# Will this change to a Trainium2 kernel pass its check?

The kernel runs 3 model parts in a row (unet, mamba780, pythia1b) on the 8 cores of one Trainium2 chip. It is written with Tile and Bass and kept as a source tree under src/, which a build step joins into one file. The check builds it, runs it in the instruction-level simulator with the race detector on, and compares the outputs with a reference. The source before the change passes.

## The change

~~~diff
--- a/src/pythia/attn.py
+++ b/src/pythia/attn.py
@@ -4,21 +4,17 @@
 def project(kit, n, ready):
     nc, m, s = kit.nc, kit.m, kit.s
     v, pe = nc.vector, nc.tensor
-    outs = (("pq", kit.ps[5][:, 0:256]), ("pk", kit.ps[5][:, 256:512]), ("pv", kit.ps[6][:, 0:256]))
+    halves = ((kit.ps[5], 0, 512), (kit.ps[6][:, 0:256], 512, 768))
     for load in range(QKV, QKV + 3):
         pe.wait_ge(s.ring[load % 8], 16 * (load // 8 + 1))
     pe.wait_ge(s.par[4], 16 * PARAM_LOADS)
     for t in range(16):
         pe.wait_ge(s.dve, ready - 15 + t)
         g = slice(32 * (t % 4), 32 * (t % 4) + 32)
-        for i, (w, ps) in enumerate(outs):
-            if w != "pk":
-                pe.matmul(ps[g], m["hA"][:, t], m[w][:, t], start=t < 4, stop=False, skip_group_check=True)
-            else:
-                pe.matmul(ps[g], m["hA"][:, t], m[w][:, t], start=False, stop=False, skip_group_check=True)
-    for i, (w, ps) in enumerate(outs):
-        row = m["brow"][:, 256 * i : 256 * i + 256]
-        mm = pe.matmul(ps[0:32], m["ones"][0:1, 0:32], row, start=False, stop=True, skip_group_check=True)
+        for ps, a, b in halves:
+            pe.matmul(ps[g], m["hA"][:, t], m["pqkv"][:, t, a:b], start=t < 4, stop=t >= 12 and t % 4 != 0)
+    for ps, a, b in halves:
+        mm = pe.matmul(ps[0:32], m["ones"][0:1, 0:32], m["brow"][:, a:b], start=False, stop=True)
     mm.then_inc(s.pe)
     qk = kit.ps[5].rearrange("p (i e) -> p i e", i=2)
     lo, hi = qk[:, :, 0:32], qk[:, :, 32:64]
--- a/src/pythia/ffn.py
+++ b/src/pythia/ffn.py
@@ -23,7 +23,7 @@
     nc.tensor.wait_ge(s.act, act)
     nc.tensor.wait_ge(s.dve, dve)
     for k in range(8):
-        mm = nc.tensor.matmul(ps[:, 32 * k : 32 * k + 32], m["upS"][:, k::8], m["sel4b"], start=True, stop=True)
+        mm = nc.tensor.matmul(ps[:, 32 * k : 32 * k + 32], m["upS"][:, 128 * k : 128 * k + 128], m["sel4b"], start=True, stop=True)
     mm.then_inc(s.pe)
     bias = m["pp"][:, BU : BU + 8].unsqueeze(2).to_broadcast([128, 8, 32])
     nc.vector.wait_ge(s.pe, n.pe + 1)
@@ -58,10 +58,10 @@
         engine = (nc.vector, nc.scalar)[k % 2]
         engine.wait_ge(s.pe, n.pe + 1)
         (nc.scalar.copy(out, kit.ps[bank]).then_inc(s.act) if k % 2 else nc.vector.tensor_copy(out, kit.ps[bank]).then_inc(s.dve))
-    pe.wait_ge(s.act, n.act + 2)
-    pe.wait_ge(s.dve, n.dve + 2)
     for c in range(16):
-        mm = pe.matmul(kit.ps[4][:, 32 * c : 32 * c + 32], m["dsb"][:, c::16], m["sel4b"], start=True, stop=True)
+        if c % 4 == 0:
+            pe.wait_ge(*((s.act, n.act + c // 8 + 1) if c // 4 % 2 else (s.dve, n.dve + c // 8 + 1)))
+        mm = pe.matmul(kit.ps[4][:, 32 * c : 32 * c + 32], m["dsb"][:, 128 * c : 128 * c + 128], m["sel4b"], start=True, stop=True)
     mm.then_inc(s.pe)
     nc.vector.wait_ge(s.pe, n.pe + 2)
     nc.vector.tensor_copy(m["part"], kit.ps[4].rearrange("p (c t) -> p c t", c=16)[:, :, FIRST:]).then_inc(s.dve)
--- a/src/pythia/final.py
+++ b/src/pythia/final.py
@@ -8,7 +8,8 @@
     g.wait_ge(s.dve, n.dve)
     exchange.send(kit, 0, m["GP"], m["part"].rearrange("p c t -> p (c t)"))
     ps = kit.ps[5][:, 0:384].rearrange("p (c t) -> p c t", c=16)
-    pe.matmul(ps, m["identb"], m["xs"][:, :, FIRST:], start=True, stop=False)
+    for lo, hi in ((0, 12), (12, 16)):
+        pe.matmul(ps[:, lo:hi], m["identb"], m["xs"][:, lo % 12 : lo % 12 + hi - lo, FIRST:], start=lo == 0, stop=False)
     pe.wait_ge(s.recv[0], 128)
     for r in range(8):
         mm = pe.matmul(kit.ps[5][:, 0:384], m["identb"], m["GP"][:, r], start=False, stop=r == 7)
@@ -21,9 +22,8 @@
             mm = pe.transpose(kit.psb((6, 0)[half])[0:24, 128 * k : 128 * k + 128], m["fin"][:, 8 * half + k], m["identb"])
         mm.then_inc(s.pe)
     v.wait_ge(s.pe, n.pe + 2)
-    dealt = m["orow"].rearrange("q (p t) -> q t p", t=16)
-    v.tensor_copy(dealt[:, 0:8], kit.psb(6)[0:24].rearrange("q (t p) -> q t p", t=8)).then_inc(s.dve)
+    v.tensor_copy(m["orow"][:, 0:1024], kit.psb(6)[0:24]).then_inc(s.dve)
     nc.scalar.wait_ge(s.pe, n.pe + 3)
-    nc.scalar.copy(dealt[:, 8:16], kit.psb(0)[0:24].rearrange("q (t p) -> q t p", t=8)).then_inc(s.act)
+    nc.scalar.copy(m["orow"][:, 1024:2048], kit.psb(0)[0:24]).then_inc(s.act)
     return n._replace(pe=n.pe + 3, act=n.act + 1, dve=n.dve + 2, sent=n.sent + 16)
 
--- a/src/pythia/norm.py
+++ b/src/pythia/norm.py
@@ -1,24 +1,30 @@
+from src.common import params
 from src.common.kit import ALU
 from src.pythia.config import BA, BD, BM, BO, EPS, GA, GM
 from src.pythia.weights import PARAM_LOADS
 R = slice(96, 128)
-def setup(kit, n):
+def setup(kit, n, bank):
     nc, m, s = kit.nc, kit.m, kit.s
-    nc.vector.wait_ge(s.par[4], 16 * PARAM_LOADS)
+    nc.tensor.wait_ge(s.par[4], 16 * PARAM_LOADS)
+    nc.tensor.wait_ge(s.dve, n.dve)
+    nc.tensor.wait_ge(s.act, n.act)
+    params.turn(kit, m["prows"][0:104], kit.psb(bank)[:, 0:104]).then_inc(s.pe)
+    nc.vector.wait_ge(s.pe, n.pe + 1)
+    nc.vector.tensor_copy(m["pp"][:, 0:104], kit.psb(bank)[:, 0:104]).then_inc(s.dve)
+    nc.vector.wait_ge(s.dve, n.dve + 1)
     nc.vector.tensor_tensor(m["bsum"], m["pp"][:, BO : BO + 16], m["pp"][:, BD : BD + 16], ALU.add).then_inc(s.dve)
-    return n._replace(dve=n.dve + 1)
+    return n._replace(pe=n.pe + 1, dve=n.dve + 2)
 def run(kit, n):
     nc, m, s = kit.nc, kit.m, kit.s
     v, pe = nc.vector, nc.tensor
     x, st = m["Z2"].rearrange("p r c -> p (r c)")[R], m["lst"][R]
     for engine in (v, pe):
         engine.wait_ge(s.recv[5], 64)
-    raw = kit.psb(3)[:, 0:512]
+    raw = kit.psb(3)[:, 0:384]
     pe.wait_ge(s.dve, n.dve)
     pe.wait_ge(s.act, n.act)
-    for t in range(16):
-        pe.transpose(raw[0:96, 32 * t : 32 * t + 32], x[:, t::16], m["identb"][R, R])
-        mm = pe.transpose(raw[96:128, 32 * t : 32 * t + 32], x[:, t:512:16], m["identb"][R, R])
+    for t in range(12):
+        mm = pe.transpose(raw[:, 32 * t : 32 * t + 32], x[:, 128 * t : 128 * t + 128], m["identb"][R, R])
     mm.then_inc(s.pe)
     nc.scalar.wait_ge(s.pe, n.pe + 1)
     nc.scalar.copy(m["xs"], raw.rearrange("p (t k) -> p t k", k=32)).then_inc(s.act)
@@ -43,13 +49,13 @@
     mm.then_inc(s.pe)
     v.wait_ge(s.act, n.act + 1)
     v.wait_ge(s.pe, n.pe + 2)
-    v.tensor_tensor(m["xh"], m["xs"], rows[:, 0:1].to_broadcast([128, 16, 32]), ALU.subtract).then_inc(s.dve)
+    v.tensor_tensor(m["xh"], m["xs"], rows[:, 0:1].to_broadcast([128, 12, 32]), ALU.subtract).then_inc(s.dve)
     v.wait_ge(s.dve, n.dve + 7)
-    v.tensor_tensor(m["xh"], m["xh"], rows[:, 1:2].to_broadcast([128, 16, 32]), ALU.mult).then_inc(s.dve)
+    v.tensor_tensor(m["xh"], m["xh"], rows[:, 1:2].to_broadcast([128, 12, 32]), ALU.mult).then_inc(s.dve)
     v.wait_ge(s.dve, n.dve + 8)
     for name, gain, shift in (("hA", GA, BA), ("hM", GM, BM)):
         for t in range(16):
             g, b = (m["pp"][:, i + t : i + t + 1] for i in (gain, shift))
-            v.tensor_scalar(m[name][:, t], m["xh"][:, t], g, b, ALU.mult, ALU.add).then_inc(s.dve)
+            v.tensor_scalar(m[name][:, t], m["xh"][:, t % 12], g, b, ALU.mult, ALU.add).then_inc(s.dve)
     return n._replace(pe=n.pe + 2, act=n.act + 1, dve=n.dve + 40, pool=n.pool + 1)
 
--- a/src/pythia/plan.py
+++ b/src/pythia/plan.py
@@ -4,9 +4,7 @@
 ROWS = [
     ("pK", 86144, (128, 24, 256), BF16, U_IN, U_O),
     ("pV", 98432, (128, 24, 256), BF16, U_IN, P_AT),
-    ("pq", 110720, (128, 16, 256), BF16, U_IN, P_QKV),
-    ("pk", 118912, (128, 16, 256), BF16, U_IN, P_QKV),
-    ("pv", 127104, (128, 16, 256), BF16, U_IN, P_QKV),
+    ("pqkv", 110720, (128, 16, 768), BF16, U_IN, P_QKV),
     ("pup", 135296, (128, 16, 1024), BF16, U_IN, P_FF),
     ("KT", 15360, (128, 24, 2, 128), BF16, U_O, P_AT),
     ("pwo", 86144, (128, 2, 2048), BF16, M_SSD, P_FF),
@@ -14,11 +12,12 @@
     ("pdA", 51200, (128, 2, 2048), BF16, M_SSD, P_FF),
     ("pdC", 60608, (128, 2, 2048), BF16, M_SSD, P_FF),
     ("pdD", 110720, (128, 3, 2048), BF16, P_AT, P_FF),
+    ("prows", C, (128, 128), BF16, U_IN, P_LN),
     ("brow", C + 256, (1, 768), BF16, U_IN, P_QKV),
     ("cs", C + 1792, (128, 2, 32), BF16, U_IN, P_QKV),
-    ("pp", C + 1920, (128, 104), BF16, U_IN, P_END),
-    ("xh", 3072, (128, 16, 32), F32, P_LN, P_LN),
-    ("xs", 39936, (128, 16, 32), BF16, P_LN, P_END),
+    ("pp", C + 1920, (128, 112), F32, U_O, P_END),
+    ("xh", 3072, (128, 12, 32), F32, P_LN, P_LN),
+    ("xs", 192704, (128, 12, 32), BF16, P_LN, P_END),
     ("hA", 68800, (128, 16, 32), BF16, P_LN, P_QKV),
     ("hM", 69824, (128, 16, 32), BF16, P_LN, P_FF),
     ("lst", 211968, (128, 32), F32, P_LN, P_LN),
@@ -27,10 +26,10 @@
     ("qT", 4608, (128, 2, 32), BF16, P_QKV, P_AT),
     ("s32", 4736, (128, 32), F32, P_QKV, P_AT),
     ("prod", 4864, (128, 2, 32), F32, P_QKV, P_AT),
-    ("qkvT", 192704, (128, 6, 32), F32, P_QKV, P_AT),
-    ("pTb", 71392, (128, 32), BF16, P_AT, P_AT),
-    ("mixT", 71456, (128, 2, 32), BF16, P_AT, P_FF),
-    ("sx", 71584, (32, 8), F32, P_AT, P_AT),
+    ("qkvT", 39936, (128, 6, 32), F32, P_QKV, P_AT),
+    ("pTb", 40704, (128, 32), BF16, P_AT, P_AT),
+    ("mixT", 40768, (128, 2, 32), BF16, P_AT, P_FF),
+    ("sx", 40896, (32, 8), F32, P_AT, P_AT),
     ("sall", 70848, (32, 132), F32, P_AT, P_AT),
     ("pr", 68800, (32, 132), F32, P_AT, P_AT),
     ("upS", T, (128, 1024), BF16, P_QKV, P_FF),
--- a/src/pythia/weights.py
+++ b/src/pythia/weights.py
@@ -1,29 +1,28 @@
-from src.common import stream
+from src.common import params, stream
 from src.pythia.config import PARAMS, QKV
 def cache(kit, name, at):
     src = kit.ins["pythia1b_" + {"pK": "k_past", "pV": "v_past"}[name]]
     return stream.issue(kit, at, [(kit.m[name], src.rearrange("b one r e -> r (b one) e"))])
-def dealt(tensor):
-    return tensor.rearrange("(p t) c -> p t c", p=128)
 def first(kit):
     m, ins = kit.m, kit.ins
-    at = stream.issue(kit, QKV, [(m["p" + n], dealt(ins["pythia1b_w_" + n])) for n in "qkv"])
-    src = dealt(ins["pythia1b_w_up"])
+    loads = [(m["pqkv"][:, :, 256 * i : 256 * i + 256], stream.rows(ins["pythia1b_w_" + n])) for i, n in enumerate("qkv")]
+    at = stream.issue(kit, QKV, loads)
+    src = stream.rows(ins["pythia1b_w_up"])
     return stream.issue(kit, at, [(m["pup"][:, 4 * i : 4 * i + 4], src[:, 4 * i : 4 * i + 4]) for i in range(4)])
 def rest(kit, name, at):
     m, ins = kit.m, kit.ins
-    down = dealt(ins["pythia1b_w_down"])
+    down = stream.rows(ins["pythia1b_w_down"])
     src = {"pwo": stream.rows(ins["pythia1b_w_o"]), "pdA": down[:, 0:2], "pdB": down[:, 2:3], "pdC": down[:, 3:5], "pdD": down[:, 5:8]}
     return stream.issue(kit, at, [(m[name], src[name])])
 PARAM_LOADS = len(PARAMS) + 5
 def parameters(kit):
     nc, m, ins = kit.nc, kit.m, kit.ins
-    loads, at = [], 0
+    q, sem, at = nc.scalar, kit.s.par[4], 0
     for name, k in PARAMS:
-        loads.append((m["pp"][:, at : at + k], ins["pythia1b_" + name].rearrange("(p t) -> p t", t=k)))
+        params.load_rows(kit, q, sem, m["prows"], at, ins["pythia1b_" + name])
         at += k
-    loads += [(m["brow"][:, 256 * i : 256 * i + 256], ins["pythia1b_b_" + n].unsqueeze(0)) for i, n in enumerate("qkv")]
-    loads += [(m["cs"][:, i], ins["pythia1b_" + n].rearrange("a k -> (a k)").partition_broadcast(128)) for i, n in enumerate(("cos", "sin"))]
-    for dst, src in loads:
-        nc.scalar.dma_start(out=dst, in_=src).then_inc(kit.s.par[4], 16)
+    for i, name in enumerate("qkv"):
+        q.dma_start(out=m["brow"][:, 256 * i : 256 * i + 256], in_=ins["pythia1b_b_" + name].unsqueeze(0)).then_inc(sem, 16)
+    for i, name in enumerate(("cos", "sin")):
+        q.dma_start(out=m["cs"][:, i], in_=ins["pythia1b_" + name].rearrange("a k -> (a k)").partition_broadcast(128)).then_inc(sem, 16)
 
--- a/src/schedule.py
+++ b/src/schedule.py
@@ -16,8 +16,9 @@
     recv = kit.s.recv
     weights.convs(kit)
     stream.hold(kit, recv[2], 64)
-    weights.projections(kit)
+    weights.projections(kit, "kq")
     stream.hold(kit, recv[2], 112)
+    weights.projections(kit, "v")
     at = mamba_weights.run(kit)
     pythia_weights.cache(kit, "pK", at)
     stream.hold(kit, recv[5], 48)
@@ -27,10 +28,8 @@
     n = consts.build(kit, n)
     early_loads(kit)
     n = intake.run(kit, n)
-    mamba_weights.params(kit)
-    n = conv.first(kit, n)
-    pythia_weights.parameters(kit)
-    n = conv.second(kit, n)
+    n = conv.first(kit, n, mamba_weights.params)
+    n = conv.second(kit, n, pythia_weights.parameters)
     n = attn.run(kit, n)
     n = cache.turn(kit, n, range(3), (2, 6))
     n = output.run(kit, n)
@@ -49,7 +48,7 @@
     with kit.tc.tile_critical(name="all", done=done):
         n = unet(kit, N())
         turned = n.pe
-        n = norm.setup(kit, n)
+        n = norm.setup(kit, n, 4)
         n = prenorm.setup(kit, n)
         pe.warm(kit, 1, 20)
         n = block.project(kit, n)
--- a/src/unet/conv.py
+++ b/src/unet/conv.py
@@ -89,14 +89,15 @@
     g.wait_ge(s.dve, n.dve)
     share.affine(kit, rnd)
     return n._replace(sent=n.sent + (144 if rnd == 2 else 96))
-def first(kit, n):
+def first(kit, n, then):
     n = run(kit, n, 1, "c1", C1, False)
+    then(kit)
     n = share.normalize(kit, n, 1)
     n = share.silu(kit, n, 1)
     kit.nc.gpsimd.wait_ge(kit.s.dve, n.dve)
     exchange.grant(kit, 0, [kit.m["G"]])
     return n
-def second(kit, n):
+def second(kit, n, then):
     nc, m, s = kit.nc, kit.m, kit.s
     n = run(kit, n, 2, "c2", C2, True)
     (_, cut), _ = share.parts(2)
@@ -104,5 +105,6 @@
     nc.scalar.wait_ge(s.dve, n.dve)
     for dst, ps in ((m["x2"][:, 0:cut], banks[0][:, 0:cut]), (m["x2"][:, cut:512], banks[2][:, 0 : 512 - cut]), (m["x2r"], banks[3][0:32])):
         nc.scalar.copy(dst, ps).then_inc(s.act)
+    then(kit)
     return share.normalize(kit, n._replace(act=n.act + 3), 2)
 
--- a/src/unet/weights.py
+++ b/src/unet/weights.py
@@ -1,6 +1,6 @@
 from concourse import bass
 from src.common import stream
-from src.unet.config import C1, C2, HEAD_PARAMS, PARAMS, ROWS, WK, X
+from src.unet.config import C1, C2, HEAD_PARAMS, PARAMS, ROWS, WK, WQ, WV, X
 def begin(kit):
     nc, m, ins, q = kit.nc, kit.m, kit.ins, kit.nc.scalar
     stream.issue(kit, X, [(m["xo"], ins["unet_x"].rearrange("(b p) c -> p b c", p=128))])
@@ -33,11 +33,12 @@
         loads.append((dst[:, 0:8], rows[:, 0:128].rearrange("r x c -> x r c")))
         loads += [(dst[:, 8 + a], rows[:, 128 + 16 * a : 144 + 16 * a]) for a in range(2)]
     return stream.issue(kit, at, loads)
-def projections(kit):
-    kit.core["sync"] = kit.nc.sync.partition_id()
-    at = WK
-    for name in "kqv":
-        at = heads(kit, name, at)
-    src = kit.ins["unet_w_o"].rearrange("(t p) c -> p t c", p=128)
-    return stream.issue(kit, at, [(kit.m["wo"], src)])
+def projections(kit, names):
+    if "sync" not in kit.core:
+        kit.core["sync"] = kit.nc.sync.partition_id()
+    for name in names:
+        at = heads(kit, name, {"k": WK, "q": WQ, "v": WV}[name])
+    if "v" in names:
+        src = kit.ins["unet_w_o"].rearrange("(t p) c -> p t c", p=128)
+        stream.issue(kit, at, [(kit.m["wo"], src)])
 
~~~

## Review

The diff moves xs, qkvT, pTb, mixT and sx to other offsets in src/pythia/plan.py, widens pp to 112 F32 columns, adds prows, and merges pq, pk and pv into pqkv. Which offsets and phase spans do the other rows of that file have, and which of them meet the new places?

~~~text
$ cat -n src/pythia/plan.py | sed -n '1,60p'
1	from src.common.arena import BF16, F32, M_SSD, P_AT, P_END, P_FF, P_LN, P_QKV, U_IN, U_O
2	C = 206848
3	T = 40960
4	ROWS = [
5	    ("pK", 86144, (128, 24, 256), BF16, U_IN, U_O),
6	    ("pV", 98432, (128, 24, 256), BF16, U_IN, P_AT),
7	    ("pq", 110720, (128, 16, 256), BF16, U_IN, P_QKV),
8	    ("pk", 118912, (128, 16, 256), BF16, U_IN, P_QKV),
9	    ("pv", 127104, (128, 16, 256), BF16, U_IN, P_QKV),
10	    ("pup", 135296, (128, 16, 1024), BF16, U_IN, P_FF),
11	    ("KT", 15360, (128, 24, 2, 128), BF16, U_O, P_AT),
12	    ("pwo", 86144, (128, 2, 2048), BF16, M_SSD, P_FF),
13	    ("pdB", 94336, (128, 1, 2048), BF16, M_SSD, P_FF),
14	    ("pdA", 51200, (128, 2, 2048), BF16, M_SSD, P_FF),
15	    ("pdC", 60608, (128, 2, 2048), BF16, M_SSD, P_FF),
16	    ("pdD", 110720, (128, 3, 2048), BF16, P_AT, P_FF),
17	    ("brow", C + 256, (1, 768), BF16, U_IN, P_QKV),
18	    ("cs", C + 1792, (128, 2, 32), BF16, U_IN, P_QKV),
19	    ("pp", C + 1920, (128, 104), BF16, U_IN, P_END),
20	    ("xh", 3072, (128, 16, 32), F32, P_LN, P_LN),
21	    ("xs", 39936, (128, 16, 32), BF16, P_LN, P_END),
22	    ("hA", 68800, (128, 16, 32), BF16, P_LN, P_QKV),
23	    ("hM", 69824, (128, 16, 32), BF16, P_LN, P_FF),
24	    ("lst", 211968, (128, 32), F32, P_LN, P_LN),
25	    ("qkvp", 199616, (128, 3, 256), BF16, P_QKV, P_QKV),
26	    ("rt", 59392, (128, 4, 2, 32), F32, P_QKV, P_QKV),
27	    ("qT", 4608, (128, 2, 32), BF16, P_QKV, P_AT),
28	    ("s32", 4736, (128, 32), F32, P_QKV, P_AT),
29	    ("prod", 4864, (128, 2, 32), F32, P_QKV, P_AT),
30	    ("qkvT", 192704, (128, 6, 32), F32, P_QKV, P_AT),
31	    ("pTb", 71392, (128, 32), BF16, P_AT, P_AT),
32	    ("mixT", 71456, (128, 2, 32), BF16, P_AT, P_FF),
33	    ("sx", 71584, (32, 8), F32, P_AT, P_AT),
34	    ("sall", 70848, (32, 132), F32, P_AT, P_AT),
35	    ("pr", 68800, (32, 132), F32, P_AT, P_AT),
36	    ("upS", T, (128, 1024), BF16, P_QKV, P_FF),
37	    ("dsb", T + 2048, (128, 2048), BF16, P_FF, P_FF),
38	    ("pre", 3072, (128, 8, 32), F32, P_AT, P_FF),
39	    ("hid", 4096, (128, 8, 32), BF16, P_AT, P_FF),
40	    ("part", 59392, (128, 16, 24), BF16, P_END, P_END),
41	    ("fin", 3072, (128, 16, 24), BF16, P_END, P_END),
42	    ("orow", T, (24, 2048), BF16, P_END, P_END),
43	    ("bsum", C + 2368, (128, 16), F32, U_O, P_END),
44	    ("GP", 33792, (128, 8, 384), BF16, P_LN, P_END),
45	]
~~~

In src/pythia/plan.py pp at C + 1920 now ends at C + 1920 + 448 = C + 2368, exactly where bsum starts; GP ends at 33792 + 6144 = 39936, where qkvT now starts. Which rows of other plans lie near 192704, 39936 to 40928 and C = 206848?

~~~text
$ grep -rnE '^ *\("[A-Za-z0-9]+", ([A-Z][A-Z0-9]*( \+ [0-9]+)?|19[0-9]{4}|20[0-9]{4}|21[0-9]{4}|3[0-9]{4}|4[0-9]{4}), \(|^[A-Z]+ = [0-9]{4,}' src
src/mamba/plan.py:2:D = 168064
src/mamba/plan.py:3:S = 5120
src/mamba/plan.py:4:V = 69824
src/mamba/plan.py:5:C = 209312
src/mamba/plan.py:9:    ("mpg", V, (128, 12, 256), BF16, U_IN, M_PROJ),
src/mamba/plan.py:11:    ("G0", 30720, (128, 10, 512), BF16, U_O, M_SSD),
src/mamba/plan.py:12:    ("y0n", D, (128, 4, 1536), BF16, M_SSD, P_END),
src/mamba/plan.py:13:    ("xg", D + 12288, (128, 12, 384), BF16, M_PRE, M_PROJ),
src/mamba/plan.py:14:    ("up", D + 21504, (128, 5, 388), BF16, M_PROJ, M_PROJ),
src/mamba/plan.py:15:    ("uS", D + 25408, (128, 5, 384), BF16, M_PROJ, P_AT),
src/mamba/plan.py:16:    ("sz", D + 29248, (128, 3, 384), BF16, M_PROJ, P_AT),
src/mamba/plan.py:17:    ("rbc", D + 31552, (128, 384), F32, M_PRE, M_PROJ),
src/mamba/plan.py:18:    ("t1", D + 33088, (128, 384), F32, M_SSD, P_AT),
src/mamba/plan.py:19:    ("yb", D + 34624, (128, 384), BF16, M_SSD, P_AT),
src/mamba/plan.py:20:    ("sqb", 40960, (128, 10, 384), BF16, M_PRE, M_PRE),
src/mamba/plan.py:21:    ("dup", D, (128, 384), BF16, M_PRE, M_PRE),
src/mamba/plan.py:25:    ("pm", S, (128, 36), F32, M_PRE, P_AT),
src/mamba/plan.py:26:    ("rst", S + 160, (128, 3), F32, M_PRE, M_PROJ),
src/mamba/plan.py:27:    ("mrs", S + 192, (128, 3, 2), F32, M_OUT, P_AT),
src/mamba/plan.py:31:    ("aneg", S + 320, (128, 6), F32, M_PRE, M_PROJ),
src/mamba/plan.py:32:    ("wts", S + 352, (128, 10), BF16, M_PRE, M_PRE),
src/mamba/plan.py:33:    ("dx", S + 384, (128, 3, 6), F32, M_PROJ, M_PROJ),
src/mamba/plan.py:34:    ("dl", S + 480, (128, 3, 6), F32, M_PROJ, M_PROJ),
src/mamba/plan.py:35:    ("dt", S + 576, (128, 3, 6), F32, M_PROJ, P_AT),
src/mamba/plan.py:36:    ("dA", S + 672, (128, 3, 6), F32, M_PROJ, M_SSD),
src/mamba/plan.py:37:    ("lr", S + 768, (128, 3, 6), F32, M_PROJ, M_SSD),
src/mamba/plan.py:38:    ("nlr", S + 864, (128, 3, 6), F32, M_PROJ, P_AT),
src/mamba/plan.py:39:    ("elr", S + 960, (128, 3, 6), F32, M_PROJ, P_AT),
src/mamba/plan.py:40:    ("dte", S + 1056, (128, 3, 6), F32, M_PROJ, M_SSD),
src/mamba/plan.py:41:    ("ec", S + 1152, (128, 3, 6), F32, M_PROJ, P_AT),
src/mamba/plan.py:42:    ("dAb", C, (128, 2, 18), BF16, M_PROJ, P_AT),
src/mamba/plan.py:43:    ("trib", C + 96, (128, 128), BF16, U_IN, P_AT),
src/mamba/plan.py:44:    ("vT", S + 1312, (128, 3, 384), BF16, M_PROJ, P_AT),
src/mamba/plan.py:45:    ("vdt", S + 3616, (128, 3, 384), BF16, M_PROJ, P_AT),
src/mamba/plan.py:46:    ("vs", S + 5920, (128, 3, 384), BF16, M_PROJ, P_AT),
src/mamba/plan.py:47:    ("fd", S + 8224, (128, 6, 128), BF16, M_PROJ, P_AT),
src/mamba/plan.py:48:    ("lk", 47136, (128, 2, 6, 128), BF16, M_PROJ, P_AT),
src/mamba/plan.py:49:    ("vde", V, (128, 2, 384), BF16, M_SSD, M_SSD),
src/mamba/plan.py:50:    ("pn", V + 1536, (128, 2, 128), BF16, M_SSD, M_SSD),
src/mamba/plan.py:51:    ("gT", V + 2048, (128, 3, 128), BF16, M_SSD, P_AT),
(100 lines in all)
~~~

src/mamba/plan.py puts up at 168064 + 21504 = 189568, so 5 x 388 x 2 = 3880 bytes end at 193448 and cross the new xs at 192704 to 193472; uS begins at 193472. up lives in M_PROJ, xs from P_LN. What order does src/common/arena.py, imported by the plan, give the phases, and does it check overlaps?

~~~text
$ cat -n src/common/arena.py | sed -n '1,60p'
1	from concourse import mybir
2	F32, BF16 = mybir.dt.float32, mybir.dt.bfloat16
3	BASE, TOTAL = 16512, 212800
4	SIZE = {F32: 4, BF16: 2}
5	(U_IN, U_C1, U_C2, U_QKV, U_AT, U_O, M_PRE, M_PROJ, M_SSD, M_OUT, P_LN, P_QKV, P_AT, P_FF, P_END) = range(15)
6	def nbytes(shape, dtype):
7	    n = SIZE[dtype]
8	    for d in shape[1:]:
9	        n *= d
10	    return -(-n // 32) * 32
11	def check(rows):
12	    for i, (name, off, shape, dtype, first, last) in enumerate(rows):
13	        end = off + nbytes(shape, dtype)
14	        assert off % 32 == 0 and end <= TOTAL, (name, off, end)
15	        for other, o, s, d, f, l in rows[:i]:
16	            apart = o >= end or off >= o + nbytes(s, d) or f > last or first > l
17	            assert apart and other != name, f"{name} meets {other}"
18	def place(nc, rows):
19	    check(rows)
20	    nc.alloc_sbuf_tensor("arena", [128, TOTAL], mybir.dt.uint8)
21	    return {n: nc.alloc_sbuf_tensor_at(n, list(s), d, offset=BASE + o)[:] for n, o, s, d, _, _ in rows}
22	def banks(nc):
23	    return [nc.alloc_psum_tensor(f"bank{i}", [128, 512], F32)[:] for i in range(8)]
~~~

src/common/arena.py lines 11-17 assert that no two rows share bytes in overlapping phases; line 5 puts M_PROJ before P_LN, so up and xs pass. Open: PSUM bank 4 in norm.setup, n.pe shifts, new par[4] issue points, group checks, dsb waits, 12 columns in the statistics. What order does src/schedule.py give the calls around turned and norm.setup?

~~~text
$ cat -n src/schedule.py | sed -n '8,76p'
8	from src.pythia import plan as pythia_plan
9	from src.pythia import weights as pythia_weights
10	from src.pythia.config import END, OUT, V
11	from src.unet import attn, conv, intake, output, weights
12	from src.unet import plan as unet_plan
13	GRANTS = 8
14	ROWS = [*consts.ROWS, *unet_plan.ROWS, *mamba_plan.ROWS, *pythia_plan.ROWS]
15	def early_loads(kit):
16	    recv = kit.s.recv
17	    weights.convs(kit)
18	    stream.hold(kit, recv[2], 64)
19	    weights.projections(kit)
20	    stream.hold(kit, recv[2], 112)
21	    at = mamba_weights.run(kit)
22	    pythia_weights.cache(kit, "pK", at)
23	    stream.hold(kit, recv[5], 48)
24	    pythia_weights.cache(kit, "pV", V)
25	    pythia_weights.first(kit)
26	def unet(kit, n):
27	    n = consts.build(kit, n)
28	    early_loads(kit)
29	    n = intake.run(kit, n)
30	    mamba_weights.params(kit)
31	    n = conv.first(kit, n)
32	    pythia_weights.parameters(kit)
33	    n = conv.second(kit, n)
34	    n = attn.run(kit, n)
35	    n = cache.turn(kit, n, range(3), (2, 6))
36	    n = output.run(kit, n)
37	    return cache.turn(kit, n, range(3, 6), (2, 6))
38	def settle(kit, n):
39	    g, s = kit.nc.gpsimd, kit.s
40	    for lane, count in ((6, 64), (5, 64), (7, 16), (0, 128)):
41	        g.wait_ge(s.recv[lane], count)
42	    g.wait_ge(s.sent, n.sent)
43	    g.wait_ge(s.gone, 16 * GRANTS)
44	    for i in range(8):
45	        g.wait_ge(s.ring[i], 16 * ((END - 1 - i) // 8 + 1))
46	    g.sem_inc(s.settled, 1)
47	def run(kit):
48	    s, m, done = kit.s, kit.m, {}
49	    with kit.tc.tile_critical(name="all", done=done):
50	        n = unet(kit, N())
51	        turned = n.pe
52	        n = norm.setup(kit, n)
53	        n = prenorm.setup(kit, n)
54	        pe.warm(kit, 1, 20)
55	        n = block.project(kit, n)
56	        stream.hold(kit, s.pe, turned)
57	        at = pythia_weights.rest(kit, "pwo", OUT)
58	        at = pythia_weights.rest(kit, "pdB", at)
59	        for name, group in (("pdA", 8), ("pdC", 17)):
60	            stream.hold(kit, s.pe, n.pe - proj.PE_END + group)
61	            at = pythia_weights.rest(kit, name, at)
62	        n = block.scan(kit, n)
63	        values = n.pool - 4
64	        rows = n
65	        n, qkv = pythia_block.project(kit, n)
66	        stream.hold(kit, s.pe, qkv.pe)
67	        pythia_weights.rest(kit, "pdD", at)
68	        n = pythia_block.attend(kit, n, qkv, values)
69	        settle(kit, n)
70	        done[s.act, rows.act] = [m["y0n"]]
71	        done[s.pool, rows.pool] = [m["y0n"]]
72	        done[s.act, n.act] = done[s.dve, n.dve] = [m["orow"]]
73	        done[s.pool, n.pool] = []
74	        done[s.settled, 1] = [ap for name, ap in m.items() if name not in ("y0n", "orow")] + kit.ps
75	    handover.store(kit)
76	    for b in range(3):
~~~

src/schedule.py lines 50-53 run norm.setup straight after unet and before prenorm.setup. The changed setup now writes PSUM bank 4 and adds 1 to s.pe and 2 to s.dve. Which banks, counts and waits does src/mamba/prenorm.py, called next on line 53, use?

~~~text
$ cat -n src/mamba/prenorm.py | sed -n '1,60p'
1	from src.common import params
2	from src.common.kit import ACT, ALU
3	from src.mamba.config import EPS, GA, PARAM_ROWS, TP, TV
4	from src.mamba.weights import PARAM_LOADS
5	def setup(kit, n):
6	    nc, m, s = kit.nc, kit.m, kit.s
7	    v = nc.vector
8	    nc.tensor.wait_ge(s.par[2], 16 * PARAM_LOADS)
9	    nc.tensor.wait_ge(s.act, n.act)
10	    nc.tensor.wait_ge(s.dve, n.dve)
11	    params.turn(kit, m["mrows"][0:PARAM_ROWS], kit.psb(7)[:, 0:PARAM_ROWS]).then_inc(s.pe)
12	    nc.scalar.wait_ge(s.par[2], 16 * PARAM_LOADS)
13	    nc.scalar.activation(m["aneg"], m["alog"], ACT.Exp).then_inc(s.act)
14	    for ap, value in ((m["wts"], 1.0), (m["wts"][:, 0:1], 2.0), (m["wts"][0:96, 1:2], 2.0), (m["wts"][0:16, 8:10], 2.0)):
15	        if value != 1.0:
16	            v.wait_ge(s.dve, n.dve + 1)
17	        v.memset(ap, value).then_inc(s.dve)
18	    v.wait_ge(s.pe, n.pe + 1)
19	    v.tensor_copy(m["pm"][:, 0:PARAM_ROWS], kit.psb(7)[:, 0:PARAM_ROWS]).then_inc(s.dve)
20	    v.wait_ge(s.act, n.act + 1)
21	    v.tensor_scalar_mul(m["aneg"], m["aneg"], -1.0).then_inc(s.dve)
22	    v.wait_ge(s.dve, n.dve + 5)
23	    for k in range(5):
24	        for j in range(4):
25	            col = TV + 3 * j + k if k < 3 else TP + 2 * j + k - 3
26	            v.tensor_scalar_mul(m["dg"][:, 4 * k + j], m["identb"], m["pm"][:, col : col + 1]).then_inc(s.dve)
27	    return n._replace(pe=n.pe + 1, act=n.act + 1, dve=n.dve + 26)
28	def run(kit, n):
29	    nc, m, s = kit.nc, kit.m, kit.s
30	    v, a, pe, g = nc.vector, nc.scalar, nc.tensor, nc.gpsimd
31	    x = m["G0"][:, :, 0:384]
32	    for engine in (v, a, g):
33	        engine.wait_ge(s.recv[5], 48)
34	    for i in range(2):
35	        a.dma_start(out=m["dup"][96 + 16 * i : 112 + 16 * i], in_=x[0:16, 8 + i]).then_inc(s.par[3], 16)
36	    g.tensor_copy(m["dup"][0:96], x[0:96, 1]).then_inc(s.pool)
37	    a.activation(m["sqb"][:, 5:10], x[:, 5:10], ACT.Square).then_inc(s.act)
38	    v.tensor_tensor(m["sqb"][:, 0:5], x[:, 0:5], x[:, 0:5], ALU.mult).then_inc(s.dve)
39	    for t in range(12):
40	        if t == 11:
41	            v.wait_ge(s.par[3], 32)
42	            v.wait_ge(s.pool, n.pool + 1)
43	        v.tensor_scalar_mul(m["xg"][:, t], x[:, t % 10] if t < 11 else m["dup"], m["pm"][:, GA + t : GA + t + 1]).then_inc(s.dve)
44	    v.wait_ge(s.sent, n.sent)
45	    v.memset(m["up"][:, :, 0:3], 0.0).then_inc(s.dve)
46	    ss = kit.ps[7][:, 0:3]
47	    for b in range(3):
48	        for t in range(10):
49	            if b == 0 and t in (0, 5):
50	                pe.wait_ge(*((s.act, n.act + 1) if t else (s.dve, n.dve + 1)))
51	            mm = pe.matmul(ss[:, b : b + 1], m["sqb"][:, t, 128 * b : 128 * b + 128], m["wts"][:, t : t + 1], start=t == 0, stop=t == 9)
52	    mm.then_inc(s.pe)
53	    v.wait_ge(s.pe, n.pe + 1)
54	    v.tensor_scalar(m["rst"], ss, 1.0 / 1536.0, EPS, ALU.mult, ALU.add).then_inc(s.dve)
55	    g.wait_ge(s.dve, n.dve + 15)
56	    g.tensor_tensor(m["rst"], m["rst"], m["mhalf"].to_broadcast([128, 3]), ALU.pow).then_inc(s.pool)
57	    return n._replace(pe=n.pe + 1, act=n.act + 1, dve=n.dve + 15, pool=n.pool + 2)
58	def row(kit, n):
59	    nc, m, s = kit.nc, kit.m, kit.s
60	    nc.tensor.wait_ge(s.pool, n.pool)
~~~

src/mamba/prenorm.py lines 9-11 make the tensor engine wait for s.dve at the n.dve that the new setup returns, before bank 7 is written, so its bank 4 copy is ordered before later tensor work. The diff also splits the two waits for the dsb copies in src/pythia/ffn.py into four: does the early write to kit.ps[4] meet a bank still being copied?

~~~text
$ cat -n src/pythia/ffn.py | sed -n '1,72p'
1	from src.common.kit import ACT, ALU
2	from src.pythia.config import BU, DOWN, FIRST, OUT, UP
3	BANKS = (1, 2, 3, 7)
4	def up(kit, n, ready):
5	    nc, m, s = kit.nc, kit.m, kit.s
6	    pe = nc.tensor
7	    for load in range(UP, UP + 4):
8	        pe.wait_ge(s.ring[load % 8], 16 * (load // 8 + 1))
9	    for t in range(16):
10	        pe.wait_ge(s.dve, ready - 15 + t)
11	        g = slice(32 * (t % 4), 32 * (t % 4) + 32)
12	        for i in range(2):
13	            mm = pe.matmul(kit.ps[(3, 7)[i]][g], m["hM"][:, t], m["pup"][:, t, 512 * i : 512 * i + 512], start=t < 4, stop=t >= 12)
14	    mm.then_inc(s.pe)
15	    nc.vector.wait_ge(s.pe, n.pe + 1)
16	    nc.vector.tensor_copy(m["upS"][:, 0:512], kit.ps[3]).then_inc(s.dve)
17	    nc.scalar.wait_ge(s.pe, n.pe + 1)
18	    nc.scalar.copy(m["upS"][:, 512:1024], kit.ps[7]).then_inc(s.act)
19	    return n._replace(pe=n.pe + 1, act=n.act + 1, dve=n.dve + 1)
20	def hidden(kit, n, act, dve):
21	    nc, m, s = kit.nc, kit.m, kit.s
22	    ps = kit.ps[1][:, 0:256]
23	    nc.tensor.wait_ge(s.act, act)
24	    nc.tensor.wait_ge(s.dve, dve)
25	    for k in range(8):
26	        mm = nc.tensor.matmul(ps[:, 32 * k : 32 * k + 32], m["upS"][:, k::8], m["sel4b"], start=True, stop=True)
27	    mm.then_inc(s.pe)
28	    bias = m["pp"][:, BU : BU + 8].unsqueeze(2).to_broadcast([128, 8, 32])
29	    nc.vector.wait_ge(s.pe, n.pe + 1)
30	    nc.vector.tensor_tensor(m["pre"], ps.rearrange("p (k t) -> p k t", k=8), bias, ALU.add).then_inc(s.dve)
31	    nc.scalar.wait_ge(s.dve, n.dve + 1)
32	    nc.scalar.activation(m["hid"], m["pre"], ACT.Gelu_apprx_tanh).then_inc(s.act)
33	    nc.scalar.activation(m["sx"][:, 4:5], m["mhalf"][0:32], ACT.Exp).then_inc(s.act)
34	    return n._replace(pe=n.pe + 1, act=n.act + 2, dve=n.dve + 1)
35	def product(kit, i, lhs, rhs, last):
36	    g = slice(32 * (i % 4), 32 * (i % 4) + 32)
37	    for k, bank in enumerate(BANKS):
38	        mm = kit.nc.tensor.matmul(kit.ps[bank][g], lhs, rhs[:, 512 * k : 512 * k + 512], start=i < 4, stop=last)
39	    return mm
40	def down(kit, act):
41	    pe, m, s = kit.nc.tensor, kit.m, kit.s
42	    for load in range(DOWN, DOWN + 4):
43	        pe.wait_ge(s.ring[load % 8], 16 * (load // 8 + 1))
44	    pe.wait_ge(s.act, act)
45	    rows = [m[name][:, k] for name, count in (("pdA", 2), ("pdB", 1), ("pdC", 2), ("pdD", 3)) for k in range(count)]
46	    for k in range(8):
47	        product(kit, k, m["hid"][:, k], rows[k], k in (6, 7))
48	def attended(kit, n, dve):
49	    nc, m, s = kit.nc, kit.m, kit.s
50	    pe = nc.tensor
51	    pe.wait_ge(s.ring[OUT % 8], 16 * (OUT // 8 + 1))
52	    pe.wait_ge(s.dve, dve)
53	    for e in range(2):
54	        mm = product(kit, 8 + e, m["mixT"][:, e], m["pwo"][:, e], True)
55	    mm.then_inc(s.pe)
56	    for k, bank in enumerate(BANKS):
57	        out = m["dsb"][:, 512 * k : 512 * k + 512]
58	        engine = (nc.vector, nc.scalar)[k % 2]
59	        engine.wait_ge(s.pe, n.pe + 1)
60	        (nc.scalar.copy(out, kit.ps[bank]).then_inc(s.act) if k % 2 else nc.vector.tensor_copy(out, kit.ps[bank]).then_inc(s.dve))
61	    pe.wait_ge(s.act, n.act + 2)
62	    pe.wait_ge(s.dve, n.dve + 2)
63	    for c in range(16):
64	        mm = pe.matmul(kit.ps[4][:, 32 * c : 32 * c + 32], m["dsb"][:, c::16], m["sel4b"], start=True, stop=True)
65	    mm.then_inc(s.pe)
66	    nc.vector.wait_ge(s.pe, n.pe + 2)
67	    nc.vector.tensor_copy(m["part"], kit.ps[4].rearrange("p (c t) -> p c t", c=16)[:, :, FIRST:]).then_inc(s.dve)
68	    return n._replace(pe=n.pe + 2, act=n.act + 2, dve=n.dve + 3)
~~~

In src/pythia/ffn.py, BANKS = (1, 2, 3, 7) on line 3 excludes bank 4, and in the diff the wait before each four matmuls matches the count of the copy of their dsb block, so that split closes save for older bank 4 readers. src/pythia/final.py now opens columns 288 to 384 with start False and no skip_group_check: what does the library's group check test?

~~~text
$ grep -rnE 'skip_group_check|zero_region|pending_zero|accumulation.group|group_check' lib/concourse
(library or docs, not printed)
~~~

The listing names, under lib/concourse, kernels/einsum.py lines 718 and 739, numerics/pe.py line 38 and the stubs bass_primitives_rust.pyi line 729 and mybir.pyi lines 988 and 1002, none showing the test itself. The start flag on columns 288 to 384 in src/pythia/final.py stays open. Do the docs say what start=False does to columns that no start=True covered, and when it is rejected?

~~~text
$ grep -rnE 'skip_group|start ?= ?(True|False)|start flag|group.{0,40}(bank|pending)|has_written|zero.region' docs
(library or docs, not printed)
~~~

docs/trainium-docs/memories/02-psum.md lines 124-169 say that start=True clears the written bits, not the data, of the whole bank in the 32-partition quadrants that the matmul writes, and that a start=False matmul overwrites where the bit is clear; without skip_group_check the simulator rejects it if no group is open there, if it would add onto data that the open group did not write, or if it would add in one part and overwrite in another. The splits in src/pythia/final.py and attn.py fit this. With xs cut to 12 columns, how does src/pythia/norm.py weigh the statistics between the hunks?

~~~text
$ cat -n src/pythia/norm.py | sed -n '5,56p'
5	def setup(kit, n):
6	    nc, m, s = kit.nc, kit.m, kit.s
7	    nc.vector.wait_ge(s.par[4], 16 * PARAM_LOADS)
8	    nc.vector.tensor_tensor(m["bsum"], m["pp"][:, BO : BO + 16], m["pp"][:, BD : BD + 16], ALU.add).then_inc(s.dve)
9	    return n._replace(dve=n.dve + 1)
10	def run(kit, n):
11	    nc, m, s = kit.nc, kit.m, kit.s
12	    v, pe = nc.vector, nc.tensor
13	    x, st = m["Z2"].rearrange("p r c -> p (r c)")[R], m["lst"][R]
14	    for engine in (v, pe):
15	        engine.wait_ge(s.recv[5], 64)
16	    raw = kit.psb(3)[:, 0:512]
17	    pe.wait_ge(s.dve, n.dve)
18	    pe.wait_ge(s.act, n.act)
19	    for t in range(16):
20	        pe.transpose(raw[0:96, 32 * t : 32 * t + 32], x[:, t::16], m["identb"][R, R])
21	        mm = pe.transpose(raw[96:128, 32 * t : 32 * t + 32], x[:, t:512:16], m["identb"][R, R])
22	    mm.then_inc(s.pe)
23	    nc.scalar.wait_ge(s.pe, n.pe + 1)
24	    nc.scalar.copy(m["xs"], raw.rearrange("p (t k) -> p t k", k=32)).then_inc(s.act)
25	    for i in range(3):
26	        v.bn_stats(st[:, 6 * i : 6 * i + 6], x[:, 512 * i : 512 * i + 512]).then_inc(s.dve)
27	    v.wait_ge(s.dve, n.dve + 1)
28	    v.tensor_copy(st[:, 18:24], st[:, 0:6]).then_inc(s.dve)
29	    v.wait_ge(s.dve, n.dve + 4)
30	    v.bn_aggr(st[:, 24:26], st[:, 0:24]).then_inc(s.dve)
31	    v.wait_ge(s.dve, n.dve + 5)
32	    v.tensor_scalar_add(st[:, 26:27], st[:, 25:26], EPS).then_inc(s.dve)
33	    nc.gpsimd.wait_ge(s.pool, n.pool)
34	    nc.gpsimd.wait_ge(s.dve, n.dve + 6)
35	    nc.gpsimd.tensor_tensor(st[:, 27:28], st[:, 26:27], m["mhalf"][R], ALU.pow).then_inc(s.pool)
36	    rows = kit.ps[4][:, 0:64].rearrange("p (i k) -> p i k", i=2)
37	    for i, col in enumerate((24, 27)):
38	        if i:
39	            pe.wait_ge(s.pool, n.pool + 1)
40	        else:
41	            pe.wait_ge(s.dve, n.dve + 5)
42	        mm = pe.matmul(rows[:, i], st[:, col : col + 1].to_broadcast([32, 128]), m["identf"][R, R], start=True, stop=True)
43	    mm.then_inc(s.pe)
44	    v.wait_ge(s.act, n.act + 1)
45	    v.wait_ge(s.pe, n.pe + 2)
46	    v.tensor_tensor(m["xh"], m["xs"], rows[:, 0:1].to_broadcast([128, 16, 32]), ALU.subtract).then_inc(s.dve)
47	    v.wait_ge(s.dve, n.dve + 7)
48	    v.tensor_tensor(m["xh"], m["xh"], rows[:, 1:2].to_broadcast([128, 16, 32]), ALU.mult).then_inc(s.dve)
49	    v.wait_ge(s.dve, n.dve + 8)
50	    for name, gain, shift in (("hA", GA, BA), ("hM", GM, BM)):
51	        for t in range(16):
52	            g, b = (m["pp"][:, i + t : i + t + 1] for i in (gain, shift))
53	            v.tensor_scalar(m[name][:, t], m["xh"][:, t], g, b, ALU.mult, ALU.add).then_inc(s.dve)
54	    return n._replace(pe=n.pe + 2, act=n.act + 1, dve=n.dve + 40, pool=n.pool + 1)
~~~

src/pythia/norm.py lines 25-30 take the statistics from x with the first 512 columns counted twice, not from xs, so t % 12 loses nothing. In src/schedule.py the v load now stands behind recv[2] at 112. Who raises that count, do WQ and WV keep the old ring indices, and how is PARAM_LOADS counted?

~~~text
$ grep -rnE 'recv\[|\bW[KQV]\b|PARAM_LOADS =|PARAMS =|^ *(PARAMS|BD|BO|BU|GA|GM|BA|BM)\b.*=|def (load_rows|turn|hold|issue|heads)|exchange\.send\(|share\.(affine|send)|prows|par\[[24]\]' src
src/mamba/proj.py:28:def turn(kit, bank, k, chunks):
src/mamba/handover.py:10:        nc.tensor.wait_ge(s.recv[6], 48)
src/mamba/config.py:12:GA, TV, TP, PARAM_ROWS = 0, 12, 24, 32
src/mamba/weights.py:24:PARAM_LOADS = 6 + 2 + 4
src/mamba/weights.py:39:        nc.scalar.dma_start(out=dst, in_=src).then_inc(kit.s.par[2], 16)
src/mamba/ssd.py:10:def heads(ap):
src/mamba/ssd.py:88:    exchange.send(kit, LANE[b], m[f"Y{b}"].bitcast(F32), ys[:, 0:386].bitcast(F32))
src/mamba/out.py:12:    v.wait_ge(s.recv[LANE[b]], GATHERED[b])
src/mamba/out.py:19:    pe.wait_ge(s.recv[LANE[b]], GATHERED[b])
src/mamba/out.py:32:    exchange.send(kit, ZLANE[b], m[f"Z{b}"], m["yo"][:, b])
src/mamba/prenorm.py:8:    nc.tensor.wait_ge(s.par[2], 16 * PARAM_LOADS)
src/mamba/prenorm.py:12:    nc.scalar.wait_ge(s.par[2], 16 * PARAM_LOADS)
src/mamba/prenorm.py:33:        engine.wait_ge(s.recv[5], 48)
src/pythia/norm.py:7:    nc.vector.wait_ge(s.par[4], 16 * PARAM_LOADS)
src/pythia/norm.py:15:        engine.wait_ge(s.recv[5], 64)
src/pythia/config.py:18:PARAMS = (("g_a", 16), ("b_a", 16), ("g_m", 16), ("b_m", 16), ("b_o", 16), ("b_down", 16), ("b_up", 8))
src/pythia/config.py:19:GA, BA, GM, BM, BO, BD, BU = 0, 16, 32, 48, 64, 80, 96
src/pythia/final.py:9:    exchange.send(kit, 0, m["GP"], m["part"].rearrange("p c t -> p (c t)"))
src/pythia/final.py:12:    pe.wait_ge(s.recv[0], 128)
src/pythia/attn.py:10:    pe.wait_ge(s.par[4], 16 * PARAM_LOADS)
src/pythia/attn.py:65:def turn(kit, n):
src/pythia/weights.py:18:PARAM_LOADS = len(PARAMS) + 5
src/pythia/weights.py:28:        nc.scalar.dma_start(out=dst, in_=src).then_inc(kit.s.par[4], 16)
src/pythia/cache.py:2:def turn(kit, n, groups, banks):
src/schedule.py:18:    stream.hold(kit, recv[2], 64)
src/schedule.py:20:    stream.hold(kit, recv[2], 112)
src/schedule.py:23:    stream.hold(kit, recv[5], 48)
src/schedule.py:41:        g.wait_ge(s.recv[lane], count)
src/common/params.py:1:def load_rows(kit, engine, sem, rows, first, vec):
src/common/params.py:4:def turn(kit, rows, ps):
src/common/stream.py:2:def hold(kit, sem, value):
src/common/stream.py:4:def issue(kit, first, loads, engine=None):
src/common/exchange.py:4:    kit.nc.gpsimd.remote_dma_broadcast_einops(dst, src, remote_sem=kit.s.recv[lane], local_sem=kit.s.sent, repeat=pattern, sizes=sizes or None)
src/unet/intake.py:65:    share.affine(kit, 0)
src/unet/config.py:3:PARAMS = ("g_r1", "b_r1", "g_r2", "b_r2", "g_at", "b_at")
src/unet/config.py:14:HEAD_PARAMS = ("b_q", "b_k", "b_v")
src/unet/config.py:17:X, C1, C2, WK, WQ, WV, WO, END = 0, 1, 7, 13, 19, 25, 31, 32
src/unet/output.py:9:    pe.wait_ge(s.recv[2], 128)
src/unet/output.py:10:    pe.wait_ge(s.recv[3], 16)
src/unet/output.py:24:    pe.wait_ge(s.recv[4], 16)
(57 lines in all)
~~~

src/unet/config.py line 17 gives WK, WQ, WV and WO as 13, 19, 25 and 31, the old ring order, src/pythia/config.py lines 18-19 give 104 rows in seven entries, and src/pythia/weights.py line 18 adds 5 loads to those 7; the sender for recv[2] was not shown. Which exchanges in src/unet feed lane 2, and which unet rows lie near prows, pp or xs?

~~~text
$ grep -rnE 'exchange\.send|def (affine|send|parts|spread|gather)|affine\(|recv\[|remote|^[A-Z]+ = [0-9]{4,}|, (19[0-9]{4}|20[0-9]{4}|21[0-9]{4}|18[5-9][0-9]{3}|[ABCD-Z]( \+ [0-9]+)?), \([0-9]|ps\[4\]|psb\(4\)|range\(2, 6\)' src/unet
src/unet/intake.py:63:    n = groupnorm.affine(kit, n, m["pc"][:, G1], m["pc"][:, B1], m["aff"][:, 0], kit.ps[7][:, 256:264], EPS, 1)
src/unet/intake.py:65:    share.affine(kit, 0)
src/unet/output.py:9:    pe.wait_ge(s.recv[2], 128)
src/unet/output.py:10:    pe.wait_ge(s.recv[3], 16)
src/unet/output.py:24:    pe.wait_ge(s.recv[4], 16)
src/unet/output.py:44:        exchange.send(kit, lane, m["G0"][:, 0:8, lo:hi], m["hs"][:, lo:hi])
src/unet/output.py:46:        exchange.send_rem(kit, lane, m["G0"][:, :, lo:hi], m["hr"][:, lo:hi])
src/unet/attn.py:163:        exchange.send(kit, lane, m["Gm"][:, :, lo:hi], m["hs"][:, lo:hi])
src/unet/plan.py:2:D = 168064
src/unet/plan.py:13:    ("hp", D, (128, 10, 516), BF16, U_IN, U_QKV),
src/unet/plan.py:14:    ("Gm", D + 10336, (128, 8, 640), BF16, U_QKV, U_O),
src/unet/plan.py:16:    ("hr", D + 21824, (32, 512), BF16, U_IN, U_O),
src/unet/plan.py:17:    ("hx", D + 22848, (128, 10, 128), BF16, U_QKV, U_QKV),
src/unet/plan.py:18:    ("x2", E + 864, (128, 512), F32, U_C2, U_O),
src/unet/plan.py:19:    ("x2r", E + 2912, (32, 512), F32, U_C2, U_O),
src/unet/plan.py:20:    ("rp", E + 4960, (128, 512), F32, U_C1, U_O),
src/unet/plan.py:21:    ("urow", E + 7008, (6, 160), BF16, U_IN, U_IN),
src/unet/plan.py:22:    ("crow1", E + 7328, (2, 160), BF16, U_IN, U_C1),
src/unet/plan.py:23:    ("crow2", E + 7648, (1, 160), BF16, U_IN, U_C2),
src/unet/plan.py:24:    ("urow_o", E + 7968, (1, 160), BF16, U_IN, U_O),
src/unet/plan.py:25:    ("hrow", E + 8288, (30, 128), BF16, U_IN, U_IN),
src/unet/plan.py:26:    ("pc", E + 8544, (128, 6, 2), F32, U_IN, U_C2),
src/unet/plan.py:27:    ("ph", E + 8608, (128, 30), F32, U_IN, U_IN),
src/unet/plan.py:28:    ("po", E + 8736, (128, 3, 2), F32, U_IN, U_AT),
src/unet/plan.py:29:    ("bn", E + 8768, (128, 2, 12), F32, U_IN, U_C2),
src/unet/plan.py:30:    ("mv", E + 8864, (128, 2, 3), F32, U_IN, U_C2),
src/unet/plan.py:31:    ("gs", E + 8896, (4, 4), F32, U_IN, U_C2),
src/unet/plan.py:32:    ("aff", E + 8928, (128, 3, 2, 2), F32, U_IN, U_C2),
src/unet/plan.py:33:    ("AF", E + 8992, (128, 3, 10, 2), F32, U_IN, U_QKV),
src/unet/conv.py:87:    n = groupnorm.affine(kit, n, m["pc"][:, gain], m["pc"][:, shift], m["aff"][:, rnd], banks[4], EPS, IDLE[rnd - 1])
src/unet/conv.py:90:    share.affine(kit, rnd)
src/unet/weights.py:26:        stream.hold(kit, kit.s.recv[lane], 32)
src/unet/share.py:6:def parts(rnd):
src/unet/share.py:10:def send_main(kit, rnd, lane, dst, src):
src/unet/share.py:11:    (exchange.send_woven if rnd < 2 else exchange.send)(kit, lane, dst[:, 0:8], src)
src/unet/share.py:12:def send_rem(kit, rnd, lane, dst, src):
src/unet/share.py:14:        exchange.send_woven(kit, lane, dst[:, 8:10], src)
src/unet/share.py:16:        exchange.send_rem(kit, lane, dst, src)
src/unet/share.py:17:def affine(kit, rnd):
src/unet/share.py:30:    v.wait_ge(s.recv[2], COUNT[rnd])
(41 lines in all)
~~~

src/unet/share.py line 30 waits on recv[2] at COUNT[rnd], src/unet/conv.py line 90 calls share.affine for its round, and of the unet rows shown hp, Gm, hr and hx count from D and the others from E, whose value was not shown, so the distance of those others to prows stays open. Does the second convolution's exchange raise lane 2 to 112 before attention needs the v weights?

~~~text
$ cat -n src/unet/share.py | sed -n '1,60p'
1	from src.common import exchange
2	from src.common.kit import ACT, ALU
3	from src.unet.config import SPLIT
4	COUNT = (32, 64, 112)
5	CHUNKS = (0, 2, 4, 7, 10)
6	def parts(rnd):
7	    return (0, SPLIT[rnd]), (SPLIT[rnd], 512)
8	def chunk(t):
9	    return 1 + (t >= 2) + (t >= 4) + (t >= 7)
10	def send_main(kit, rnd, lane, dst, src):
11	    (exchange.send_woven if rnd < 2 else exchange.send)(kit, lane, dst[:, 0:8], src)
12	def send_rem(kit, rnd, lane, dst, src):
13	    if rnd < 2:
14	        exchange.send_woven(kit, lane, dst[:, 8:10], src)
15	    else:
16	        exchange.send_rem(kit, lane, dst, src)
17	def affine(kit, rnd):
18	    aff, dst = kit.m["aff"][:, rnd], kit.m["AF"][:, rnd]
19	    send_main(kit, rnd, 2, dst, aff[:, 0])
20	    send_rem(kit, rnd, 2, dst, aff[0:32, 1])
21	def main(kit, rnd, i):
22	    lo, hi = parts(rnd)[i]
23	    send_main(kit, rnd, i, kit.m["G"][:, :, lo:hi], kit.m["hs"][:, lo:hi])
24	def rem(kit, rnd, i):
25	    lo, hi = parts(rnd)[i]
26	    send_rem(kit, rnd, i, kit.m["G"][:, :, lo:hi], kit.m["hr"][:, lo:hi])
27	def normalize(kit, n, rnd):
28	    v, m, s = kit.nc.vector, kit.m, kit.s
29	    af = m["AF"][:, rnd]
30	    v.wait_ge(s.recv[2], COUNT[rnd])
31	    for i, (lo, hi) in enumerate(parts(rnd)):
32	        v.wait_ge(s.recv[i], COUNT[rnd])
33	        for t in range(10):
34	            v.tensor_scalar(m["hp"][:, t, 2 + lo : 2 + hi], m["G"][:, t, lo:hi], af[:, t, 0:1], af[:, t, 1:2], ALU.mult, ALU.add).then_inc(s.dve)
35	    return n._replace(dve=n.dve + 20)
36	def silu(kit, n, rnd):
37	    a, m, s = kit.nc.scalar, kit.m, kit.s
38	    for i, (lo, hi) in enumerate(parts(rnd)):
39	        for c in range(4):
40	            a.wait_ge(s.dve, n.dve - 20 + 10 * i + CHUNKS[c + 1])
41	            tiles = m["hp"][:, CHUNKS[c] : CHUNKS[c + 1], 2 + lo : 2 + hi]
42	            a.activation(tiles, tiles, ACT.Silu).then_inc(s.act)
43	    return n._replace(act=n.act + 8)
~~~

src/unet/share.py lines 4 and 17-30 show COUNT[2] = 112 and normalization waiting for lane 2 at that same 112, so the v load can be released before attention. Still open are the unet offsets counted from E, older bank 4 readers on the scalar engine, and the bodies in src/common/params.py. Does the changed kernel pass with these weighed as unlikely to fail?

## Verdict

1. The change moves weights from dealt to row order, loads pp through prows and bank 4, cuts xs to 12 columns, and delays some loads.
2. Values: norm.py lines 25-30 take statistics from x with its first 512 columns repeated, so t % 12 keeps the features; upS, dsb and orow change order together.
3. Memory: arena.py lines 11-17 refuse overlaps in phase. pp ends at bsum; qkvT starts where GP ends. up lies over the new xs only in M_PROJ. The tensor waits at norm.py lines 17-18 and the scalar wait at line 23 stand before the xs copy. The unet rows based on E were not resolved, so prows is likely apart.
4. Setup: the tensor engine waits for par[4], act and dve before bank 4; prenorm.py lines 9-10 wait for its returned counts. PARAMS has 104 rows in seven entries, and with the five loads of brow and cs PARAM_LOADS is 12, which fits if load_rows issues one DMA, which is likely.
5. PSUM: BANKS in ffn.py omits bank 4, and each four matmuls wait for the copy of their dsb block. Older scalar readers of bank 4 remain open, likely ordered.
6. Groups: 02-psum.md allows the clear columns in final.py to be overwritten inside the open group; attn.py closes quadrants 1 to 3 at t = 13 to 15 and quadrant 0 at the bias.
7. Queue: the v load waits for lane 2 at 112, which share.py line 30 also needs before attention, so no cycle appears; WV = 25 keeps the ring order. The heaviest risk, a blocked queue, is likely closed.

Forecast: passes.

## The check

~~~text
tile_stack_unet_mamba780_pythia1b.py: 36 modules, 1822 lines
Relative error of output 0 in the simulator: 3.719e-03
Relative error of output 1 in the simulator: 5.310e-03
Relative error of output 2 in the simulator: 6.141e-03
1 passed
~~~

## What the pass rests on

The changed kernel passed, with relative errors of 3.719e-03, 5.310e-03 and 6.141e-03, which does not say why. The diff of src/pythia/ffn.py replaced two full waits by one wait for each four matmuls. How do those lines stand now, and is another wait placed between the copies and the matmuls?

~~~text
$ cat -n src/pythia/ffn.py | sed -n '48,68p'
48	def attended(kit, n, dve):
49	    nc, m, s = kit.nc, kit.m, kit.s
50	    pe = nc.tensor
51	    pe.wait_ge(s.ring[OUT % 8], 16 * (OUT // 8 + 1))
52	    pe.wait_ge(s.dve, dve)
53	    for e in range(2):
54	        mm = product(kit, 8 + e, m["mixT"][:, e], m["pwo"][:, e], True)
55	    mm.then_inc(s.pe)
56	    for k, bank in enumerate(BANKS):
57	        out = m["dsb"][:, 512 * k : 512 * k + 512]
58	        engine = (nc.vector, nc.scalar)[k % 2]
59	        engine.wait_ge(s.pe, n.pe + 1)
60	        (nc.scalar.copy(out, kit.ps[bank]).then_inc(s.act) if k % 2 else nc.vector.tensor_copy(out, kit.ps[bank]).then_inc(s.dve))
61	    for c in range(16):
62	        if c % 4 == 0:
63	            pe.wait_ge(*((s.act, n.act + c // 8 + 1) if c // 4 % 2 else (s.dve, n.dve + c // 8 + 1)))
64	        mm = pe.matmul(kit.ps[4][:, 32 * c : 32 * c + 32], m["dsb"][:, 128 * c : 128 * c + 128], m["sel4b"], start=True, stop=True)
65	    mm.then_inc(s.pe)
66	    nc.vector.wait_ge(s.pe, n.pe + 2)
67	    nc.vector.tensor_copy(m["part"], kit.ps[4].rearrange("p (c t) -> p c t", c=16)[:, :, FIRST:]).then_inc(s.dve)
68	    return n._replace(pe=n.pe + 2, act=n.act + 2, dve=n.dve + 3)
~~~

src/pythia/ffn.py lines 61-63 hold the sole waits between the four copies of line 60 and the matmuls of line 64, each taking one count of s.dve or s.act. If the later three waits go, does the simulator name a race, or does the check on unwritten bytes speak first?

~~~text
$ grep -rnE 'RaceCondition|race detector|uninitialized|potentially conflicting' docs
(library or docs, not printed)
~~~

In the docs listing, docs/trainium-docs/memories/02-psum.md line 206 says that the simulator's race detector raises PsumBankConflict when two engines touch the same PSUM bank and quadrant without an order between them; which check speaks first for SBUF was not seen there. Line 63 of src/pythia/ffn.py is the guard that the change itself reworked. With its two s.act waits gone, does the run report a race on dsb or a bad read?

In src/pythia/ffn.py line 63 makes the tensor engine wait for s.act before c = 4 and c = 12, so that the scalar copies of dsb blocks 1 and 3 on line 60 are complete before the matmuls of line 64 read them. The patch keeps the s.dve waits for blocks 0 and 2 and drops just the two s.act waits. The vector copies do not order the scalar copies, so the matmuls at c = 4 to 7 and 12 to 15 read dsb unordered with its writer; the race detector should report this.

~~~diff
--- a/src/pythia/ffn.py
+++ b/src/pythia/ffn.py
@@ -59,7 +59,7 @@
         engine.wait_ge(s.pe, n.pe + 1)
         (nc.scalar.copy(out, kit.ps[bank]).then_inc(s.act) if k % 2 else nc.vector.tensor_copy(out, kit.ps[bank]).then_inc(s.dve))
     for c in range(16):
-        if c % 4 == 0:
+        if c % 8 == 0:
             pe.wait_ge(*((s.act, n.act + c // 8 + 1) if c // 4 % 2 else (s.dve, n.dve + c // 8 + 1)))
         mm = pe.matmul(kit.ps[4][:, 32 * c : 32 * c + 32], m["dsb"][:, 128 * c : 128 * c + 128], m["sel4b"], start=True, stop=True)
     mm.then_inc(s.pe)
~~~

Data race: the race detector likely raises RaceCondition on dsb between a scalar copy and a tensor matmul at c = 4; a bad read is less likely, if the scalar copy has not yet written.

~~~text
tile_stack_unet_mamba780_pythia1b.py: 36 modules, 1822 lines
E   concourse.bass_interp.WorkerRaceCondition: Worker process crashed during simulation: 3 (exit code 1), 4 (exit code 1), 7 (exit code 1), 8 (exit code 1)
E   Worker 3 raised bass_rust.RaceCondition: Single-core race (core 2)
E   READ(timed_kernel/dsb_228) without proper synchronization with prior op WRITE(timed_kernel/dsb_228) which is Activation instruction #158, but this READ is only synchronized with Activation instructions through #157.
E   Prior Instruction I-2789 : ACT TensorCopy wait:S[pe_at]>=118 out=[dt.bfloat16@timed_kernel/dsb_228_set+512:[[2048, 128], [1, 512]]] in=[dt.float32@bank2_set:[[512, 128], [1, 512]]]  update:S[act_at]++1 layer=timed_kernel
E   Current Instruction I-2799 :  PE Matmult out=[dt.float32@bank4_set+128:[[512, 128], [1, 32]]] in=[dt.bfloat16@timed_kernel/sel4b_101_set:[[32, 128], [1, 32]], dt.bfloat16@timed_kernel/dsb_228_set+512:[[2048, 128], [1, 128]]] start_tensor_calc=True stop_tensor_calc=True tile_size=(128, 128) tile_position=(0, 0)  layer=timed_kernel
E   Prior WRITE AP: PhysicalAccessPattern(ap=[[2048, 128], [1, 512]], offset=512, dtype=dt.bfloat16, dynamic_ap_info=None, memref='timed_kernel/dsb_228', memsetref='timed_kernel/dsb_228_set', shape_register=None, bass_ap=None)
E   Current READ AP: PhysicalAccessPattern(ap=[[2048, 128], [1, 128]], offset=512, dtype=dt.bfloat16, dynamic_ap_info=None, memref='timed_kernel/dsb_228', memsetref='timed_kernel/dsb_228_set', shape_register=None, bass_ap=None)
E   Shadow view of prior WRITE:2596
E   Shadow view of current READ:1375
E   Prior Instruction Traceback:
E     File "test_sim_stack_unet_mamba780_pythia1b.py", line 1161, in test_tile_stack_unet_mamba780_pythia1b
E       _rtest()
E     File "test_sim_stack_unet_mamba780_pythia1b.py", line 867, in test_tile_stack_unet_mamba780_pythia1b
E       _ret = tile_stack_unet_mamba780_pythia1b_kernel(tc, ins, outs)
E     File "src/main.py:10, in tile_stack_unet_mamba780_pythia1b_kernel
E       schedule__run(kit)
E     File "src/schedule.py:67, in schedule__run
E       n = pythia_block__attend(kit, n, qkv, values)
E     File "src/pythia/block.py:24, in pythia_block__attend
E       n = pythia_ffn__attended(kit, n, mixed)
E     File "src/pythia/ffn.py:60, in pythia_ffn__attended
E       (nc.scalar.copy(out, kit.ps[bank]).then_inc(s.act) if k % 2 else nc.vector.tensor_copy(out, kit.ps[bank]).then_inc(s.dve))
E   Current Instruction Traceback:
E     File "test_sim_stack_unet_mamba780_pythia1b.py", line 1161, in test_tile_stack_unet_mamba780_pythia1b
E       _rtest()
E     File "test_sim_stack_unet_mamba780_pythia1b.py", line 867, in test_tile_stack_unet_mamba780_pythia1b
E       _ret = tile_stack_unet_mamba780_pythia1b_kernel(tc, ins, outs)
E     File "src/main.py:10, in tile_stack_unet_mamba780_pythia1b_kernel
E       schedule__run(kit)
E     File "src/schedule.py:67, in schedule__run
E       n = pythia_block__attend(kit, n, qkv, values)
E     File "src/pythia/block.py:24, in pythia_block__attend
E       n = pythia_ffn__attended(kit, n, mixed)
E     File "src/pythia/ffn.py:64, in pythia_ffn__attended
E       mm = pe.matmul(kit.ps[4][:, 32 * c : 32 * c + 32], m["dsb"][:, 128 * c : 128 * c + 128], m["sel4b"], start=True, stop=True)
E   caused by RuntimeError: in instruction I-2799: OpDebugInfo(OpDebugInfoData { op_name: None, tensorizer_id: None, filename: Some("tile_stack_unet_mamba780_pythia1b.py"), lineno: Some(956), bass_funcname: Some("pythia_ffn__attended"), kernel_name: Some("test_tile_stack_unet_mamba780_pythia1b:timed_kernel"), 
E   (The other workers' errors are in this exception's `raised`, and on stderr.)
1 failed
~~~

## Why

In src/pythia/ffn.py the vector engine copies dsb blocks 0 and 2 and raises s.dve, while the scalar engine copies blocks 1 and 3 and raises s.act. In the changed version, line 63 makes the tensor engine wait for the matching count before each four matmuls, and this version passed. With the two s.act waits dropped, the run failed with RaceCondition: the matmul of line 64 read dsb at offset 512, synchronized with Activation instructions through #157, while the scalar copy of line 60 was #158. The runs do not isolate the s.dve waits, the bank 4 setup, the moved tiles or the later v load.

Before the change and in the version that passed, the tensor engine waited on the copying engine's semaphore before reading each dsb block; without the s.act waits, the run reported a race on block 1.

Read before the verdict: src/pythia/plan.py:1-60, src/common/arena.py:1-60, src/schedule.py:8-76, src/mamba/prenorm.py:1-60, src/pythia/ffn.py:1-72, src/pythia/norm.py:5-56, src/unet/share.py:1-60.
